# Will this change to a Trainium2 kernel pass its check?

The kernel runs 3 model parts in a row (glmedge, zamba, falcon3) on the 8 cores of one Trainium2 chip. It is written with Tile and Bass and kept as a source tree under src/, which a build step joins into one file. The check builds it, runs it in the instruction-level simulator with the race detector on, and compares the outputs with a reference. The source before the change passes.

## The change

~~~diff
--- a/src/falcon3/attend.py
+++ b/src/falcon3/attend.py
@@ -6,12 +6,13 @@
     k.pe.wait_ge(s.const_pool, consts.QM)
     k.pe.wait_ge(s.kt_dve, 8)
     k.pe.wait_ge(s.fx_dve, 13)
-    for b in range(16):
+    for i in range(4):
         for c in range(2):
-            last = k.pe.matmul(k.bank[1][0:32, 0:257], t.qm[:, c, b * 32:b * 32 + 32], t.kT[:, b, c, 0:257], start=b + c == 0, stop=b == 15 and c == 1)
+            for n in range(4):
+                last = k.pe.matmul(k.bank[1][32 * n:32 * n + 32, 0:257], t.qm[:, c, n, 32 * i:32 * i + 32], t.kT[:, 4 * n + i, c, 0:257], start=i + c == 0, stop=i == 3 and c == 1)
     last.then_inc(s.fx_pe, 1)
 def softmax(k):
-    t, s, ps, st = k.t, k.s, k.bank[1][0:32, 0:257], k.t.fstat
+    t, s, ps, st = k.t, k.s, k.bank[1][:, 0:257], k.t.fstat
     step = lambda i: i.then_inc(s.fx_dve, 1)
     k.dve.wait_ge(s.fx_pe, 3)
     step(k.dve.tensor_reduce(out=st[:, 0:1], in_=ps, axis=AX.X, op=OP.max))
@@ -25,18 +26,19 @@
     step(k.dve.tensor_scalar(out=t.fp[:, 0:257], in0=t.fp[:, 0:257], scalar1=st[:, 3:4], scalar2=None, op0=OP.mult))
 def turn(k):
     t, s = k.t, k.s
-    half, row = k.bank[1][:].bitcast(BF16), k.bank[1][:, 64:96]
+    half, row = k.bank[1].bitcast(BF16), k.bank[1][:, 128:256]
     k.pe.wait_ge(s.fx_dve, 17)
-    for i in range(2):
-        k.pe.transpose(half[:, i * 32:(i + 1) * 32], t.fp[:, i * 128:(i + 1) * 128], t.ident[0:32, 0:32])
-    k.pe.matmul(row, t.fp[:, 256:257].to_broadcast([32, 128]), t.ident[0:32, 0:32], start=True, stop=True).then_inc(s.fx_pe, 1)
+    for h in range(2):
+        k.pe.transpose(half[:, h * 128:(h + 1) * 128], t.fp[:, h * 128:(h + 1) * 128], t.ident[:])
+    k.pe.matmul(row, t.fp[:, 256:257].to_broadcast([128, 128]), t.ident[:], start=True, stop=True).then_inc(s.fx_pe, 1)
     k.dve.wait_ge(s.fx_pe, 4)
-    k.dve.tensor_copy(t.fpT[:].rearrange("p i n -> p (i n)"), half[:, 0:64]).then_inc(s.fx_dve, 1)
-    k.dve.tensor_copy(t.fpb[:], row).then_inc(s.fx_dve, 1)
+    k.dve.tensor_copy(t.fpT[:].rearrange("p h n j -> p (h n j)"), half[:, 0:256]).then_inc(s.fx_dve, 1)
+    k.dve.tensor_copy(t.fpb[:].rearrange("p n j -> p (n j)"), row).then_inc(s.fx_dve, 1)
     k.dve.wait_ge(s.fx_dve, 19)
-    wide = [128, 2, 16, 2]
-    k.dve.tensor_tensor(out=t.fnew[:], in0=t.fa[:, 6:8, :].unsqueeze(3).to_broadcast(wide),
-                        in1=t.fpb[:].rearrange("p (b g) -> p b g", g=2).unsqueeze(1).to_broadcast(wide), op=OP.mult).then_inc(s.fx_dve, 1)
+    wide = [128, 4, 4, 2]
+    for c in range(2):
+        k.dve.tensor_tensor(out=t.fnew[:, c], in0=t.fa[:, 6 + c, :].rearrange("p (n i) -> p n i", n=4).unsqueeze(3).to_broadcast(wide),
+                            in1=t.fpb[:, :, 0:8].rearrange("p n (i g) -> p n i g", g=2), op=OP.mult).then_inc(s.fx_dve, 1)
 def mix(k):
     t, s, ps = k.t, k.s, k.bank[1]
     k.pe.wait_ge(s.fx_dve, 19)
@@ -44,11 +46,12 @@
         k.pe.wait_ge(s.full[plan.V[i]], plan.FULL_V[i])
     for c in range(2):
         for b in range(16):
-            cache = stream.view(k, plan.V[b // 8], 8, 2, 256)[:, b % 8]
+            cache, i = stream.view(k, plan.V[b // 8], 8, 2, 256)[:, b % 8], 2 * (b % 4)
             for h in range(2):
-                last = k.pe.matmul(ps[:, 32 * c + 2 * b:32 * c + 2 * b + 2], cache[:, h, c * 128:(c + 1) * 128], t.fpT[:, h, 2 * b:2 * b + 2], start=h == 0, stop=h == 1)
+                last = k.pe.matmul(ps[:, 32 * c + 2 * b:32 * c + 2 * b + 2], cache[:, h, c * 128:(c + 1) * 128], t.fpT[:, h, b // 4, i:i + 2], start=h == 0, stop=h == 1)
     last.then_inc(s.fx_pe, 1)
     k.dve.wait_ge(s.fx_pe, 5)
-    k.dve.wait_ge(s.fx_dve, 20)
-    k.dve.tensor_tensor(out=t.fmT[:], in0=t.fnew[:], in1=ps[:, 0:64].rearrange("p (c b g) -> p c b g", c=2, g=2), op=OP.add).then_inc(s.fx_dve, 1)
+    k.dve.wait_ge(s.fx_dve, 21)
+    flat = lambda a: a.rearrange("p c n i g -> p (c n i g)")
+    k.dve.tensor_tensor(out=t.fmT[:].rearrange("p c b g -> p (c b g)"), in0=flat(t.fnew[:]), in1=ps[:, 0:64], op=OP.add).then_inc(s.fx_dve, 1)
 
--- a/src/falcon3/final.py
+++ b/src/falcon3/final.py
@@ -6,10 +6,10 @@
     k.dve.wait_ge(s.fin_here, 16)
     for i in range(2):
         k.dve.tensor_tensor(out=t.fsum[:, i, :], in0=two(t.fin[:, 4 * i:4 * i + 2, :]), in1=two(t.fin[:, 4 * i + 2:4 * i + 4, :]), op=OP.add).then_inc(s.fx_dve, 1)
-    k.dve.wait_ge(s.fx_dve, 24)
+    k.dve.wait_ge(s.fx_dve, 25)
     a, b = (t.fsum[:, i, :].rearrange("p (h n i) -> p n h i", h=2, n=16) for i in range(2))
     k.dve.tensor_tensor(out=t.fy[:], in0=a, in1=b, op=OP.add).then_inc(s.fx_dve, 1)
-    k.pe.wait_ge(s.fx_dve, 25)
+    k.pe.wait_ge(s.fx_dve, 26)
     k.pe.wait_ge(s.z_dve, 3)
     k.pe.wait_ge(s.fd_act, 12)
     for j, bank in enumerate(BANKS):
--- a/src/falcon3/keys.py
+++ b/src/falcon3/keys.py
@@ -5,7 +5,7 @@
     t, s, i = k.t, k.s, b // 8
     half = k.bank[1][:].bitcast(BF16)
     if b == 0:
-        k.pe.wait_ge(s.vd_dve, 1)
+        k.pe.wait_ge(s.cv_dve, 6)
     if b % 8 == 0:
         k.pe.wait_ge(s.full[plan.K[i]], plan.FULL_K[i])
     if b > 0:
--- a/src/falcon3/loads.py
+++ b/src/falcon3/loads.py
@@ -1,4 +1,4 @@
-from src.common import stream
+from src.common import exchange, stream
 from src.falcon3 import plan
 def _cache(k, slots, name, free):
     out = []
@@ -8,6 +8,7 @@
         out.append((slot, free[i], [(to[:, a:a + 4, :], of[:, a:a + 4, :]) for a in (0, 4)]))
     return out
 def keys(k):
+    k.sp.wait_ge(k.s.recv[exchange.X2][2], 16)
     return _cache(k, plan.K, "k_past", (None, (k.s.down_pe, 12)))
 def loads(k):
     s, w = k.s, lambda name: k.ins["falcon3_" + name].rearrange("(k p) c -> p k c", p=128)
--- a/src/falcon3/oproj.py
+++ b/src/falcon3/oproj.py
@@ -3,7 +3,7 @@
 from src.falcon3 import plan
 def project(k):
     t, s, ps = k.t, k.s, k.bank[1]
-    k.pe.wait_ge(s.fx_dve, 21)
+    k.pe.wait_ge(s.fx_dve, 22)
     for i in range(2):
         k.pe.wait_ge(s.full[plan.O[i]], plan.FULL_O[i])
     for n in range(16):
@@ -13,6 +13,6 @@
     k.dve.wait_ge(s.fx_pe, 6)
     four = lambda a: a.rearrange("p (r m i) -> p r m i", r=8, m=2)
     k.dve.scalar_tensor_tensor(out=four(t.part[:]), in0=t.xr[:, :, 64:96].rearrange("p r (m i) -> p r m i", m=2), scalar=0.25, in1=four(ps[:, 0:256]), op0=OP.mult, op1=OP.add).then_inc(s.fx_dve, 1)
-    k.pool.wait_ge(s.fx_dve, 22)
+    k.pool.wait_ge(s.fx_dve, 23)
     k.pool.remote_dma_broadcast_einops(t.fin[:].bitcast(I32), t.part[:].bitcast(I32), remote_sem=s.fin_here, local_sem=s.sent, repeat="R p c -> S p R c")
 
--- a/src/falcon3/plan.py
+++ b/src/falcon3/plan.py
@@ -2,14 +2,14 @@
 SCALE = 0.0625
 S5, S4 = 5 * 8192, 4 * 8192
 PLAN = [
-    ("kT", "keys", 0, [128, 16, 2, 258], BF16), ("qm", "keys", 16512, [128, 2, 544], BF16), ("yo", "keys", 0, [32, 2048], BF16),
+    ("kT", "keys", 0, [128, 16, 2, 258], BF16), ("qm", "keys", 16512, [128, 2, 4, 136], BF16), ("yo", "keys", 0, [32, 2048], BF16),
     ("m_x3", "message", 16000, [128, 8, 96], BF16), ("xr", "message", 14464, [128, 8, 96], BF16),
     ("fin", "weights", S4, [128, 8, 256], BF16),
     ("sx", "weights", S5, [128, 2, 32], BF16), ("fsq", "weights", S5 + 128, [128, 2, 32], BF16), ("fss", "weights", S5 + 256, [128, 16], F32),
     ("frs", "weights", S5 + 320, [128, 16], F32), ("fa", "weights", S5 + 384, [128, 8, 16], F32), ("ft", "weights", S5 + 896, [128, 2, 3, 16], F32),
-    ("fp", "weights", S5 + 1280, [32, 258], BF16), ("fpT", "weights", S5 + 1824, [128, 2, 32], BF16), ("fpb", "weights", S5 + 1952, [128, 32], F32),
-    ("fnew", "weights", S5 + 2080, [128, 2, 16, 2], F32), ("fmT", "weights", S5 + 2336, [128, 2, 16, 2], BF16), ("fstat", "weights", S5 + 2464, [32, 4], F32),
-    ("part", "weights", S5 + 2496, [128, 256], BF16), ("fsum", "keys", 4096, [128, 2, 512], F32), ("fy", "keys", 8192, [128, 16, 2, 16], BF16),
+    ("fp", "weights", S5 + 1280, [128, 258], BF16), ("fpT", "weights", S5 + 1824, [128, 2, 4, 32], BF16), ("fpb", "weights", S5 + 2336, [128, 4, 32], F32),
+    ("fnew", "weights", S5 + 2848, [128, 2, 4, 4, 2], F32), ("fmT", "weights", S5 + 3104, [128, 2, 16, 2], BF16), ("fstat", "weights", S5 + 3232, [128, 4], F32),
+    ("part", "weights", S5 + 3264, [128, 256], BF16), ("fsum", "keys", 4096, [128, 2, 512], F32), ("fy", "keys", 8192, [128, 16, 2, 16], BF16),
 ]
 K, V, Q, WK, WV, O = (8, 9), (3, 2), (10, 0), 11, 1, (8, 9)
 FULL_K, FULL_V, FULL_Q, FULL_WK, FULL_WV, FULL_O = (32, 64), (96, 96), (64, 96), 32, 96, (64, 96)
--- a/src/falcon3/qkv.py
+++ b/src/falcon3/qkv.py
@@ -42,7 +42,7 @@
     k.dve.wait_ge(s.fx_dve, 9)
     k.dve.wait_ge(s.kt_act, 8)
     for c, (x, op) in enumerate(((lo, OP.subtract), (hi, OP.add))):
-        q = t.qm[:, c, :].rearrange("p (b s) -> p s b", s=34)[:, 0:2, :]
+        q = t.qm[:, c].rearrange("p n (b s) -> p s (n b)", s=34)[:, 0:2, :]
         step(k.dve.scalar_tensor_tensor(out=q, in0=x[:, 0:2, :], scalar=cos, in1=t.ft[:, c, 0:2, :], op0=OP.mult, op1=op))
         step(k.dve.scalar_tensor_tensor(out=t.kT[:, :, c, 256], in0=x[:, 2, :], scalar=cos, in1=t.ft[:, c, 2, :], op0=OP.mult, op1=op))
 
--- a/src/glmedge/ffn.py
+++ b/src/glmedge/ffn.py
@@ -1,8 +1,8 @@
 from src.common import exchange, matmul, norm, stream
 from src.common.types import AF, OP
 from src.glmedge import plan
-STEPS = ((0, 0), (1, 0), (0, 1), (1, 1), (2, 0), (2, 1))
-READY = (9, 12, 18)
+STEPS = ((0, 0), (1, 0), (2, 0), (0, 1), (1, 1), (2, 1))
+READY = (12, 15, 18)
 BANKS = ((4, 6), (7, 3))
 def statistics(k, b):
     k.act.preload_act_table_set(norm.TABLE)
@@ -11,24 +11,22 @@
 def spread(k, b):
     k.pe.wait_ge(k.s.own_act, 2)
     norm.spread(k, 3 + b, 5, 3 * b + 9)
-def project(k, f):
+def project(k, f, up):
     s, (b, half) = k.s, STEPS[f]
-    if f in (0, 2):
-        for up in range(2):
-            k.pe.wait_ge(s.full[plan.WGU[half] + up], 32)
+    if f in (0, 3):
+        k.pe.wait_ge(s.full[plan.WGU[half] + up], 32)
     if f == 0:
         k.pe.wait_ge(s.att_act, 6)
     elif f == 1:
         k.pe.wait_ge(s.ss_dve, 3)
     else:
-        k.pe.wait_ge(s.ffn_dve, 3 * f - 4)
+        k.pe.wait_ge(s.ffn_dve, 3 * f - 5 + up)
     k.pe.wait_ge(s.recv[exchange.X1][b], 16)
     x, w = exchange.place(k, exchange.X1, b), stream.area(k, plan.WGU[half], 3, 2, 16, 384)
-    for up in range(2):
-        for j in range(3):
-            pairs = [(w[:, up, c, j * 128:(j + 1) * 128], x[:, c // 2, c % 2 * 128:c % 2 * 128 + 128]) for c in range(16)]
-            last = matmul.run(k, k.bank[BANKS[f % 2][up]][:, j * 128:(j + 1) * 128], pairs)
-        last.then_inc(s.ffn_pe, 1)
+    for j in range(3):
+        pairs = [(w[:, up, c, j * 128:(j + 1) * 128], x[:, c // 2, c % 2 * 128:c % 2 * 128 + 128]) for c in range(16)]
+        last = matmul.run(k, k.bank[BANKS[f % 2][up]][:, j * 128:(j + 1) * 128], pairs)
+    last.then_inc(s.ffn_pe, 1)
 def activate(k, f):
     t, s, i, (b, half) = k.t, k.s, f % 2, STEPS[f]
     three = lambda a: a.rearrange("p (j t) -> p j t", j=3)
--- a/src/glmedge/loads.py
+++ b/src/glmedge/loads.py
@@ -17,7 +17,7 @@
     to, of = stream.view(k, plan.WO, 16, 256), _w(k, "w_o").rearrange("(k p) c -> p k c", p=128)
     return [(plan.WO, None, [(to[:, a:a + 8, :], of[:, a:a + 8, :]) for a in (0, 8)])] + _columns(k, plan.WGU[0], 0)
 def late(k):
-    k.sp.wait_ge(k.s.recv[exchange.X1][1], 16)
+    k.sp.wait_ge(k.s.recv[exchange.X1][0], 16)
     out, of = _columns(k, plan.WGU[1], 1), _w(k, "w_down").rearrange("(j p) c -> p j c", p=128)
     for i, free in enumerate((None, None, (k.s.qkv_pe, 3))):
         to = stream.view(k, plan.WD[i], 2, 2048)
--- a/src/schedule.py
+++ b/src/schedule.py
@@ -17,7 +17,7 @@
     vectors.angles(k)
     stream.emit(k, loads.first(k))
     vectors.load(k)
-    for layer_loads in (loads.early, vectors.steps, loads.late, zloads.early, zloads.last, floads.keys, floads.loads, floads.last):
+    for layer_loads in (loads.early, vectors.steps, loads.late, zloads.early, floads.keys, zloads.last, floads.loads, floads.last):
         stream.emit(k, layer_loads(k))
     k.act.preload_act_table_set(norm.TABLE)
     consts.emit(k)
@@ -72,33 +72,30 @@
     oproj.project(k, 2)
     oproj.hand_over(k, 1)
     oproj.residual(k, 2)
-    ffn.statistics(k, 0)
-    ffn.project(k, 0)
-    oproj.hand_over(k, 2)
-    oproj.tell(k)
-    ffn.spread(k, 0)
-    ffn.activate(k, 0)
-    for b in (1, 2):
-        ffn.statistics(k, b)
-        ffn.project(k, b)
-        ffn.spread(k, b)
-        ffn.activate(k, b)
-    ffn.project(k, 3)
-    ffn.activate(k, 3)
+    feed(k, 0, lambda: (oproj.hand_over(k, 2), oproj.tell(k)))
+    feed(k, 1)
+    feed(k, 2)
+    feed(k, 3)
     down.project(k, 0, FRONT + REAR)
-    ffn.project(k, 4)
-    ffn.activate(k, 4)
+    feed(k, 4)
     down.project(k, 1, FRONT)
     down.add(k, 0)
     down.project(k, 1, REAR)
-    ffn.project(k, 5)
-    down.hand_over(k, 0)
-    ffn.activate(k, 5)
+    feed(k, 5, lambda: down.hand_over(k, 0))
     zprep.emit(k)
     down.project(k, 2, FRONT)
     down.add(k, 1)
     down.project(k, 2, REAR)
     down.hand_over(k, 1)
+def feed(k, f, between=lambda: None):
+    if f < 3:
+        ffn.statistics(k, f)
+    ffn.project(k, f, 0)
+    between()
+    ffn.project(k, f, 1)
+    if f < 3:
+        ffn.spread(k, f)
+    ffn.activate(k, f)
 def zamba_front(k):
     project.statistics(k, 0)
     for part in range(2):
@@ -139,36 +136,36 @@
     for i in range(4, 6):
         conv.convolve(k, i)
     link.products(k)
+    for b in range(3):
+        keys.turn(k, b)
     for r in range(3):
         link.values(k, r)
 def zamba_back(k):
     turn = lambda *which: [keys.turn(k, i) for i in which]
     for g in range(2):
         scan.fade(k, 0, g, 0)
-        turn(g)
+        turn(3 + g)
     project.gate_silu(k, 0)
     scan.mix(k, 0, 0)
     scan.mix(k, 0, 1)
     gate.emit(k, 0)
-    scan.fade(k, 1, 0, 0)
-    turn(2)
-    scan.fade(k, 1, 0, 1)
-    turn(3, 4)
+    for r in range(2):
+        scan.fade(k, 1, 0, r)
+        turn(5 + r)
     zoproj.project(k, 0, FRONT)
     gate.sums(k, 0)
     zoproj.project(k, 0, REAR)
     for b in range(3):
         outputs.arrived(k, 0, b)
-    scan.fade(k, 1, 1, 0)
-    turn(5, 6)
-    scan.fade(k, 1, 1, 1)
-    turn(7, 8)
-    project.gate(k, 2, 0)
+    for r in range(2):
+        scan.fade(k, 1, 1, r)
+        turn(7 + r)
     project.gate_silu(k, 1)
     scan.mix(k, 1, 0)
     scan.mix(k, 1, 1)
     gate.emit(k, 1)
-    project.gate(k, 2, 1)
+    for part in range(2):
+        project.gate(k, 2, part)
     project.gate_scale(k, 2)
     project.gate_silu(k, 2)
     zoproj.add(k, 0)
@@ -192,18 +189,18 @@
     gate.emit(k, 2)
     attend.scores(k)
     attend.softmax(k)
-    zoproj.add(k, 1)
     zoproj.project(k, 2, FRONT)
-    zoproj.store(k, 1)
     gate.sums(k, 2)
+    zoproj.project(k, 2, REAR)
     attend.turn(k)
-    zoproj.project(k, 2, REAR)
     attend.mix(k)
     foproj.project(k)
+    zoproj.add(k, 1)
+    zoproj.store(k, 1)
+    for b in range(2):
+        outputs.arrived(k, 1, b)
     zoproj.add(k, 2)
     zoproj.store(k, 2)
-    for b in range(2):
-        outputs.arrived(k, 1, b)
     final.emit(k)
 def run(tc, ins, outs):
     k = Kernel(tc, ins, outs)
--- a/src/zamba/gate.py
+++ b/src/zamba/gate.py
@@ -31,10 +31,10 @@
         k.pe.wait_ge(s.bc_act, 9)
         k.pe.wait_ge(s.out_act, 3)
     else:
-        k.pe.wait_ge(s.bc_act, 9 + b)
-        k.pe.wait_ge(s.x3_dve, 2 * b - 1)
+        k.pe.wait_ge(s.bc_act, 10)
+        k.pe.wait_ge(s.x3_dve, 1)
         k.pe.wait_ge(s.fx_act, 5)
-        k.pe.wait_ge(s.out_act, 1 + 2 * b)
+        k.pe.wait_ge(s.out_act, 2 + b)
     norm.partial(k, k.t.gq[:], ps)
     k.dve.wait_ge(s.ss_pe, 7 + b)
     k.dve.wait_ge(s.part_sent[(3 + b) % 2], 16 * ((3 + b) // 2))
--- a/src/zamba/link.py
+++ b/src/zamba/link.py
@@ -9,7 +9,7 @@
         k.act.wait_ge(s.lk_pe, (1, 3, 3)[r])
         k.act.activation(t.link[:, r, r * 128:], places[r], AF.Copy, scale=0.25).then_inc(s.lk_act, 1)
 def values(k, r):
-    t, s, half = k.t, k.s, k.bank[1 + r][:].bitcast(BF16)
+    t, s, half = k.t, k.s, k.bank[(0, 2, 3)[r]].bitcast(BF16)
     k.pe.wait_ge(s.cv_dve, 6)
     for b in range(4):
         last = k.pe.transpose(half[:, b * 128:(b + 1) * 128], t.uT[:, b, r * 128:(r + 1) * 128], t.ident[:])
--- a/src/zamba/loads.py
+++ b/src/zamba/loads.py
@@ -1,5 +1,5 @@
 import concourse.bass as bass
-from src.common import exchange, stream
+from src.common import stream
 from src.zamba import plan
 def _halves(k, slots, of, free):
     out = []
@@ -12,14 +12,13 @@
     u, pair = k.ins["zamba_w_u"].rearrange("(k p) c -> p k c", p=128), k.pid // 2
     to = stream.view(k, plan.PG, 16, 128)
     out = [(plan.PG, (s.oproj_pe, 3), [(to[:, :, 64 * i:64 * i + 64], u[:, :, bass.ds(pair * 64 + c, 64)]) for i, c in enumerate((4096, 4352))])]
-    out += _halves(k, plan.V, u[:, :, bass.ds(k.pid * 512, 512)], ((s.qkv_pe, 3), (s.ffn_pe, 10)))
+    out += _halves(k, plan.V, u[:, :, bass.ds(k.pid * 512, 512)], ((s.qkv_pe, 3), (s.ffn_pe, 6)))
     out += _halves(k, plan.Z, k.ins["zamba_w_z"].rearrange("(k p) c -> p k c", p=128), (None, None))
     return out
 def last(k):
-    k.sp.wait_ge(k.s.recv[exchange.X2][2], 16)
     of, out = k.ins["zamba_w_o"].rearrange("(j p) c -> p j c", p=128), []
     for i, slot in enumerate(plan.O):
         to = stream.view(k, slot, 2, 2048)
-        out.append((slot, None, [(to[:, j], of[:, 2 * i + j]) for j in range(2)]))
+        out.append((slot, (k.s.ffn_pe, 12), [(to[:, j], of[:, 2 * i + j]) for j in range(2)]))
     return out
 
--- a/src/zamba/oproj.py
+++ b/src/zamba/oproj.py
@@ -8,6 +8,7 @@
             k.pe.wait_ge(s.full[plan.O[i]], plan.FULL_O[i])
         k.pe.wait_ge(s.lk_act, 3)
     k.pe.wait_ge(s.gt_dve, 4 * b + 4)
+    k.pe.wait_ge(s.zs_dve, min(b + 2, 3))
     weights = lambda j: stream.view(k, plan.O[j // 2], 2, 2048)[:, j % 2, :]
     partial.groups(k, 3 + b, b, span, (6, 7), weights, [t.mg[:, b % 2, j, :] for j in range(4)], (s.zo_pe, s.zo_act, s.zo_dve))
     if span[-1] < 3:
@@ -24,7 +25,7 @@
     k.act.wait_ge(s.recv[exchange.ZPART][b], 16)
     norm.gathered(k, 9 + b, exchange.sums(k, exchange.ZPART, b), 4096, t.eps5)
     k.pe.wait_ge(s.recv[exchange.ZPART][b], 16)
-    k.pe.wait_ge(s.ss_dve, 7 + b)
+    k.pe.wait_ge(s.ss_dve, (7, 9, 9)[b])
     k.pe.wait_ge(s.out_act, 3 + b)
     partial.add(k, exchange.ZPART, b, ps[:, 0:256]).then_inc(s.za_pe, 1)
     norm.spread(k, 9 + b, 5, 27 + 3 * b, first=256)
@@ -35,7 +36,7 @@
     k.dve.tensor_tensor(out=t.x3[:, :, cols], in0=t.zy[:], in1=t.x2[:, :, cols], op=OP.add).then_inc(s.x3_dve, 1)
 def store(k, b):
     k.pe.wait_ge(k.s.x3_dve, 2 * b + 2)
-    k.pe.wait_ge(k.s.ss_dve, (8, 8, 9)[b])
+    k.pe.wait_ge(k.s.ss_dve, (8, 9, 9)[b])
     outputs.turn(k, 1, b, k.t.x3, k.bank[5][:])
     outputs.send(k, 1, b)
 
--- a/src/zamba/project.py
+++ b/src/zamba/project.py
@@ -47,7 +47,7 @@
         k.pe.wait_ge(s.ss_dve, 5)
         k.pe.wait_ge(s.zs_dve, b)
         if b == 2:
-            k.pe.wait_ge(s.lk_act, 3)
+            k.pe.wait_ge(s.zo_dve, 2)
     for j in (2 * part, 2 * part + 1):
         last = matmul.run(k, k.bank[7][:, j * 128:(j + 1) * 128], [(_weights(k, plan.Z, c, slice(j * 128, j * 128 + 128)), _x(k, c, b)) for c in range(16)])
     if part:
~~~

## Review

The diff moves loads, waits, banks and tile layouts across three layers. Hazards to close: the fx_dve counts, the bank handoffs, ffn_pe counts, the moved loads. Which semaphores do the ffn steps signal, and on which counts do their readers wait?

~~~text
$ cat -n src/glmedge/ffn.py | sed -n '1,44p'
1	from src.common import exchange, matmul, norm, stream
2	from src.common.types import AF, OP
3	from src.glmedge import plan
4	STEPS = ((0, 0), (1, 0), (0, 1), (1, 1), (2, 0), (2, 1))
5	READY = (9, 12, 18)
6	BANKS = ((4, 6), (7, 3))
7	def statistics(k, b):
8	    k.act.preload_act_table_set(norm.TABLE)
9	    k.act.wait_ge(k.s.recv[exchange.X1][b], 16)
10	    norm.gathered(k, 3 + b, exchange.sums(k, exchange.X1, b), 2048, k.t.eps6)
11	def spread(k, b):
12	    k.pe.wait_ge(k.s.own_act, 2)
13	    norm.spread(k, 3 + b, 5, 3 * b + 9)
14	def project(k, f):
15	    s, (b, half) = k.s, STEPS[f]
16	    if f in (0, 2):
17	        for up in range(2):
18	            k.pe.wait_ge(s.full[plan.WGU[half] + up], 32)
19	    if f == 0:
20	        k.pe.wait_ge(s.att_act, 6)
21	    elif f == 1:
22	        k.pe.wait_ge(s.ss_dve, 3)
23	    else:
24	        k.pe.wait_ge(s.ffn_dve, 3 * f - 4)
25	    k.pe.wait_ge(s.recv[exchange.X1][b], 16)
26	    x, w = exchange.place(k, exchange.X1, b), stream.area(k, plan.WGU[half], 3, 2, 16, 384)
27	    for up in range(2):
28	        for j in range(3):
29	            pairs = [(w[:, up, c, j * 128:(j + 1) * 128], x[:, c // 2, c % 2 * 128:c % 2 * 128 + 128]) for c in range(16)]
30	            last = matmul.run(k, k.bank[BANKS[f % 2][up]][:, j * 128:(j + 1) * 128], pairs)
31	        last.then_inc(s.ffn_pe, 1)
32	def activate(k, f):
33	    t, s, i, (b, half) = k.t, k.s, f % 2, STEPS[f]
34	    three = lambda a: a.rearrange("p (j t) -> p j t", j=3)
35	    bc = t.bc[:, 3 + b, :].unsqueeze(1).to_broadcast([128, 3, 128])
36	    k.dve.wait_ge(s.bc_act, 4 + b)
37	    for up, to in ((0, t.gs), (1, t.us)):
38	        k.dve.wait_ge(s.ffn_pe, 2 * f + up + 1)
39	        k.dve.tensor_tensor(out=three(to[:, i]), in0=three(k.bank[BANKS[i][up]][:, 0:384]), in1=bc, op=OP.mult).then_inc(s.ffn_dve, 1)
40	    k.act.wait_ge(s.ffn_dve, 3 * f + 1)
41	    k.act.activation(t.silu[:, i], t.gs[:, i], AF.Silu).then_inc(s.ffn_act, 1)
42	    k.dve.wait_ge(s.ffn_act, f + 1)
43	    k.dve.wait_ge(s.ffn_dve, 3 * f + 2)
44	    k.dve.tensor_tensor(out=t.hid[:, 3 * half:3 * half + 3, b * 128:(b + 1) * 128], in0=three(t.silu[:, i]), in1=three(t.us[:, i]), op=OP.mult).then_inc(s.ffn_dve, 1)
~~~

The ffn lines show gs, us and hid as counts 3f+1, 3f+2 and 3f+3 of ffn_dve, so the new wait 3f-5+up names the read of bank BANKS[f % 2][up] by step f-2, and READY (12, 15, 18) fits the new steps. Which slots does the plan of glmedge give to WGU, WD and WO?

~~~text
$ cat -n src/glmedge/plan.py | sed -n '1,16p'
1	from src.common.types import BF16, F32
2	SCALE = 0.088388348
3	PLAN = [
4	    ("x", "gather", 12384, [128, 3, 2048], BF16), ("xg", "gather", 24768, [128, 16, 384], BF16),
5	    ("xT", "state", 0, [128, 2, 384], BF16), ("xTg", "state", 1536, [128, 2, 384], F32), ("x1", "state", 4608, [128, 2, 384], F32),
6	    ("x2", "state", 7680, [128, 2, 384], BF16), ("hid", "message", 12928, [128, 6, 384], BF16),
7	    ("p", "keys", 0, [128, 6, 384], BF16), ("pT", "keys", 4608, [128, 2, 3, 384], BF16), ("junk", "keys", 9216, [128, 2048], BF16),
8	    ("cosd", "keys", 13312, [128, 3, 128], BF16), ("sind", "keys", 14080, [128, 3, 128], BF16), ("stat", "keys", 14848, [128, 4, 6], F32),
9	    ("cosT", "scratch", 0, [128, 384], F32), ("sinT", "scratch", 1536, [128, 384], F32), ("raw", "scratch", 3072, [128, 2, 3, 128], BF16),
10	    ("ra", "scratch", 5632, [128, 3, 128], F32), ("rb", "scratch", 7168, [128, 3, 128], F32), ("rot", "scratch", 8704, [128, 3, 384], BF16),
11	    ("v", "scratch", 11008, [128, 3, 128], BF16),
12	    ("gs", "scratch", 0, [128, 2, 384], F32), ("us", "scratch", 3072, [128, 2, 384], F32), ("silu", "scratch", 6144, [128, 2, 384], F32),
13	    ("sq", "scratch", 11776, [128, 2, 2, 128], BF16),
14	]
15	WKV, WQ, WO, WGU, WD = 0, 1, 2, (3, 6), (9, 10, 0)
16	FULL_WD = (32, 32, 64)
~~~

src/glmedge/plan.py puts WGU at slots 3 and 6 (line 26 of ffn.py views each as an area of 3 slots) and WD at 9, 10, 0. Which slots does zamba give to O, V, Z and PG, and with which full counts?

~~~text
$ cat -n src/zamba/plan.py | sed -n '1,19p'
1	from src.common.types import BF16, F32
2	PLAN = [
3	    ("diag", "scratch", 0, [128, 5, 4, 128], BF16), ("sz", "scratch", 2048, [128, 2, 512], BF16),
4	    ("zs", "gather", 20576, [128, 2, 512], BF16),
5	    ("skipv", "scratch", 4096, [128, 512], BF16),
6	    ("u", "scratch", 5120, [128, 5, 388], BF16), ("pz", "scratch", 5120, [128, 4, 512], BF16),
7	    ("uT", "scratch", 9216, [128, 4, 384], BF16), ("pg", "scratch", 12288, [64, 2, 384], BF16), ("link", "scratch", 13824, [128, 3, 384], BF16),
8	    ("vd", "scratch", 16128, [128, 3, 512], BF16), ("ez", "scratch", 19200, [128, 2, 512], BF16),
9	    ("ga", "state", 0, [128, 512], BF16), ("gg", "state", 1024, [128, 512], BF16), ("gq", "state", 2048, [128, 4, 128], BF16),
10	    ("zy", "state", 3072, [128, 2, 128], F32), ("nrun", "state", 4096, [128, 384], BF16), ("th", "state", 4864, [128, 512], BF16),
11	    ("dx", "state", 5888, [128, 3, 8], F32), ("dl", "state", 5984, [128, 3, 8], F32), ("dt", "state", 6080, [128, 3, 8], F32),
12	    ("dh", "state", 6176, [128, 3, 8], F32), ("da", "state", 6272, [128, 3, 8], F32), ("dr", "state", 6368, [128, 3, 8], F32),
13	    ("split", "state", 6464, [128, 2, 3, 24], BF16), ("ea", "state", 6752, [128, 8], F32), ("skip", "state", 6784, [128, 4], BF16),
14	    ("go", "state", 6816, [128, 4], BF16), ("run", "state", 6848, [128, 384], BF16),
15	    ("mg", "message", 0, [128, 2, 4, 128], BF16),
16	    ("x3", "message", 12928, [128, 2, 384], BF16),
17	]
18	PG, V, Z, O = 2, (1, 3), (4, 5), (6, 7)
19	FULL_PG, FULL_V, FULL_Z, FULL_O = 64, (64, 64), (64, 32), (64, 64)
~~~

The zamba plan gives V (1, 3), Z (4, 5), O (6, 7); step 2 is now the last half-0 step, so ffn_pe 6 covers slots 3 to 5, and ffn_pe 12 covers slots 6 and 7. Which banks, tiles and semaphores does src/zamba/oproj.py use for project, add and store?

~~~text
$ cat -n src/zamba/oproj.py | sed -n '1,40p'
1	from src.common import exchange, norm, outputs, partial, stream
2	from src.common.types import OP
3	from src.zamba import plan
4	def project(k, b, span):
5	    t, s = k.t, k.s
6	    if (b, span[0]) == (0, 0):
7	        for i in range(2):
8	            k.pe.wait_ge(s.full[plan.O[i]], plan.FULL_O[i])
9	        k.pe.wait_ge(s.lk_act, 3)
10	    k.pe.wait_ge(s.gt_dve, 4 * b + 4)
11	    weights = lambda j: stream.view(k, plan.O[j // 2], 2, 2048)[:, j % 2, :]
12	    partial.groups(k, 3 + b, b, span, (6, 7), weights, [t.mg[:, b % 2, j, :] for j in range(4)], (s.zo_pe, s.zo_act, s.zo_dve))
13	    if span[-1] < 3:
14	        return
15	    if b == 0:
16	        k.pool.wait_ge(s.credit[1], 16)
17	    k.pool.wait_ge(s.zo_act, 2 * b + 2)
18	    k.pool.wait_ge(s.zo_dve, 2 * b + 2)
19	    k.pool.wait_ge(s.ss_dve, 7 + b)
20	    exchange.send(k, exchange.ZPART, b, t.m_part[:, (3 + b) % 2], s.part_sent[(3 + b) % 2])
21	def add(k, b):
22	    t, s, cols, ps = k.t, k.s, slice(b * 128, (b + 1) * 128), k.bank[5]
23	    k.act.preload_act_table_set(norm.TABLE)
24	    k.act.wait_ge(s.recv[exchange.ZPART][b], 16)
25	    norm.gathered(k, 9 + b, exchange.sums(k, exchange.ZPART, b), 4096, t.eps5)
26	    k.pe.wait_ge(s.recv[exchange.ZPART][b], 16)
27	    k.pe.wait_ge(s.ss_dve, 7 + b)
28	    k.pe.wait_ge(s.out_act, 3 + b)
29	    partial.add(k, exchange.ZPART, b, ps[:, 0:256]).then_inc(s.za_pe, 1)
30	    norm.spread(k, 9 + b, 5, 27 + 3 * b, first=256)
31	    k.dve.wait_ge(s.bc_act, 10 + b)
32	    k.dve.wait_ge(s.x3_dve, 2 * b)
33	    k.dve.tensor_tensor(out=t.zy[:], in0=ps[:, 0:256].rearrange("p (m t) -> p m t", m=2), in1=t.bc[:, 3 + b, :].unsqueeze(1).to_broadcast([128, 2, 128]), op=OP.mult).then_inc(s.x3_dve, 1)
34	    k.dve.wait_ge(s.x3_dve, 2 * b + 1)
35	    k.dve.tensor_tensor(out=t.x3[:, :, cols], in0=t.zy[:], in1=t.x2[:, :, cols], op=OP.add).then_inc(s.x3_dve, 1)
36	def store(k, b):
37	    k.pe.wait_ge(k.s.x3_dve, 2 * b + 2)
38	    k.pe.wait_ge(k.s.ss_dve, (8, 8, 9)[b])
39	    outputs.turn(k, 1, b, k.t.x3, k.bank[5][:])
40	    outputs.send(k, 1, b)
~~~

What does src/common/partial.py wait for and increment in groups and add?

~~~text
$ cat -n src/common/partial.py | sed -n '1,27p'
1	from src.common import exchange, matmul
2	def groups(k, n, b, span, banks, weights, features, sems):
3	    pe, act, dve = sems
4	    message = k.t.m_part[:, n % 2]
5	    for q in span:
6	        i = 4 * b + q
7	        ps, before = k.bank[banks[i % len(banks)]], i - len(banks)
8	        if before >= 0:
9	            k.pe.wait_ge(act if before % 2 == 0 else dve, before // 2 + 1)
10	        for j in range(4):
11	            cols = slice((4 * q + j) * 128, (4 * q + j + 1) * 128)
12	            last = matmul.run(k, ps[:, j * 128:(j + 1) * 128], [(weights(f)[:, cols], x) for f, x in enumerate(features)])
13	        last.then_inc(pe, 1)
14	        out, of = message[:, 2 * q:2 * q + 2, 0:256], ps[:].rearrange("p (s c) -> p s c", s=2)
15	        engine = k.act if q % 2 == 0 else k.dve
16	        engine.wait_ge(pe, i + 1)
17	        if q < 2 and n >= 2:
18	            engine.wait_ge(k.s.part_sent[n % 2], 16 * (n // 2))
19	        if q % 2 == 0:
20	            k.act.copy(out, of).then_inc(act, 1)
21	        else:
22	            k.dve.tensor_copy(out, of).then_inc(dve, 1)
23	def add(k, kind, b, out):
24	    parts = exchange.place(k, kind, b)
25	    for r in range(8):
26	        last = k.pe.matmul(out, k.t.ident[:], parts[:, r, 0:256], start=r == 0, stop=r == 7)
27	    return last
~~~

Open is bank 7, shared by the output groups and project.gate: what do lk_act 3, zs_dve and zo_dve 2 order there?

~~~text
$ cat -n src/zamba/project.py | sed -n '1,73p'
1	from src.common import exchange, matmul, norm, stream
2	from src.common.types import AF, OP
3	from src.zamba import plan
4	def _weights(k, slots, c, cols):
5	    return stream.view(k, slots[c // 8], 8, 512)[:, c % 8, cols]
6	def _x(k, c, b):
7	    return exchange.place(k, exchange.X2, b)[:, c // 2, c % 2 * 128:c % 2 * 128 + 128]
8	def project(k, b, part):
9	    s = k.s
10	    if part == 0:
11	        if b == 0:
12	            k.pe.wait_ge(s.full[plan.PG], plan.FULL_PG)
13	            for i in range(2):
14	                k.pe.wait_ge(s.full[plan.V[i]], plan.FULL_V[i])
15	            k.pe.wait_ge(s.down_act, 6)
16	            k.pe.wait_ge(s.down_dve, 6)
17	        elif b == 2:
18	            k.pe.wait_ge(s.zu_dve, 2)
19	        k.pe.wait_ge(s.recv[exchange.X2][b], 16)
20	    for j in (2 * part, 2 * part + 1):
21	        matmul.run(k, k.bank[b % 2][:, j * 128:(j + 1) * 128], [(_weights(k, plan.V, c, slice(j * 128, j * 128 + 128)), _x(k, c, b)) for c in range(16)])
22	    if part:
23	        w = stream.view(k, plan.PG, 16, 128)
24	        matmul.run(k, k.bank[2 + b % 2][:, 0:128], [(w[:, c, :], _x(k, c, b)) for c in range(16)]).then_inc(s.zp_pe, 1)
25	def statistics(k, b):
26	    k.act.preload_act_table_set(norm.TABLE)
27	    k.act.wait_ge(k.s.recv[exchange.X2][b], 16)
28	    norm.gathered(k, 6 + b, exchange.sums(k, exchange.X2, b), 2048, k.t.eps5)
29	def spread(k, b):
30	    if b > 0:
31	        k.pe.wait_ge(k.s.out_act, 2)
32	    norm.spread(k, 6 + b, 5, 18 + 3 * b)
33	def scale(k, b):
34	    t, s, cols = k.t, k.s, slice(4 + b * 128, 132 + b * 128)
35	    k.dve.wait_ge(s.zc_dve, 21)
36	    k.dve.wait_ge(s.bc_act, 7 + b)
37	    k.dve.wait_ge(s.zp_pe, b + 1)
38	    k.dve.tensor_tensor(out=t.u[:, 0:4, cols], in0=k.bank[b % 2][:].rearrange("p (j t) -> p j t", j=4), in1=t.bc[:, b, :].unsqueeze(1).to_broadcast([128, 4, 128]), op=OP.mult).then_inc(s.zu_dve, 1)
39	    k.dve.tensor_tensor(out=t.u[:, 4, cols], in0=k.bank[2 + b % 2][:, 0:128], in1=t.bc[:, b, :], op=OP.mult).then_inc(s.zu_dve, 1)
40	def gate(k, b, part):
41	    s = k.s
42	    if part == 0:
43	        if b == 0:
44	            for i in range(2):
45	                k.pe.wait_ge(s.full[plan.Z[i]], plan.FULL_Z[i])
46	        k.pe.wait_ge(s.x2_dve, 4)
47	        k.pe.wait_ge(s.ss_dve, 5)
48	        k.pe.wait_ge(s.zs_dve, b)
49	        if b == 2:
50	            k.pe.wait_ge(s.lk_act, 3)
51	    for j in (2 * part, 2 * part + 1):
52	        last = matmul.run(k, k.bank[7][:, j * 128:(j + 1) * 128], [(_weights(k, plan.Z, c, slice(j * 128, j * 128 + 128)), _x(k, c, b)) for c in range(16)])
53	    if part:
54	        last.then_inc(s.z_pe, 1)
55	def gate_scale(k, b):
56	    t, s = k.t, k.s
57	    k.dve.wait_ge(s.z_pe, b + 1)
58	    k.dve.wait_ge(s.x2_dve, 9)
59	    if b == 2:
60	        k.dve.wait_ge(s.z_dve, 1)
61	    k.dve.tensor_tensor(out=t.zs[:, b % 2, :].rearrange("p (j t) -> p j t", j=4), in0=k.bank[7].rearrange("p (j t) -> p j t", j=4),
62	                        in1=t.bc[:, b, :].unsqueeze(1).to_broadcast([128, 4, 128]), op=OP.mult).then_inc(s.zs_dve, 1)
63	def gate_silu(k, b):
64	    t, s = k.t, k.s
65	    k.act.wait_ge(s.zs_dve, b + 1)
66	    k.act.wait_ge(s.cv_dve, 6)
67	    k.act.wait_ge(s.z_dve, b)
68	    k.act.activation(t.th[:], t.zs[:, b % 2, :], AF.Tanh, scale=0.5).then_inc(s.z_act, 1)
69	    k.dve.wait_ge(s.z_act, b + 1)
70	    k.dve.wait_ge(s.cv_pe, 6)
71	    if b == 2:
72	        k.dve.wait_ge(s.gt_dve, 3)
73	    k.dve.scalar_tensor_tensor(out=t.sz[:, b % 2, :], in0=t.th[:], scalar=1.0, in1=t.zs[:, b % 2, :], op0=OP.add, op1=OP.mult).then_inc(s.z_dve, 1)
~~~

Bank 7 is ordered by zo_dve 2 and zs_dve 3. Which banks do products and values in src/zamba/link.py use, before keys.turn moves ahead of values?

~~~text
$ cat -n src/zamba/link.py | sed -n '1,20p'
1	from src.common.types import AF, BF16, OP
2	def products(k):
3	    t, s = k.t, k.s
4	    k.pe.wait_ge(s.cv_dve, 2)
5	    places = [k.bank[6][:, 0:384], k.bank[7][:, 0:256], k.bank[7][:, 256:384]]
6	    for r in range(3):
7	        k.pe.matmul(places[r], t.pg[:, 0, r * 128:(r + 1) * 128], t.pg[:, 1, r * 128:], start=True, stop=True).then_inc(s.lk_pe, 1)
8	    for r in range(3):
9	        k.act.wait_ge(s.lk_pe, (1, 3, 3)[r])
10	        k.act.activation(t.link[:, r, r * 128:], places[r], AF.Copy, scale=0.25).then_inc(s.lk_act, 1)
11	def values(k, r):
12	    t, s, half = k.t, k.s, k.bank[1 + r][:].bitcast(BF16)
13	    k.pe.wait_ge(s.cv_dve, 6)
14	    for b in range(4):
15	        last = k.pe.transpose(half[:, b * 128:(b + 1) * 128], t.uT[:, b, r * 128:(r + 1) * 128], t.ident[:])
16	    last.then_inc(s.vd_pe, 1)
17	    k.dve.wait_ge(s.vd_pe, r + 1)
18	    k.dve.wait_ge(s.dt_dve, 6)
19	    k.dve.tensor_tensor(out=t.vd[:, r, :].rearrange("p (h e) -> p h e", e=64), in0=half[:, 0:512].rearrange("p (h e) -> p h e", e=64),
20	                        in1=t.dh[:, r, :].unsqueeze(2).to_broadcast([128, 8, 64]), op=OP.mult).then_inc(s.vd_dve, 1)
~~~

Which banks do fade and mix in src/zamba/scan.py use, and with which waits on vd_dve?

~~~text
$ cat -n src/zamba/scan.py | sed -n '1,48p'
1	from src.common import consts
2	from src.common.types import AF, OP
3	def tile(b, g, r):
4	    return (b + 1) * (b + g) + r
5	def group_of(q):
6	    b = 0 if q < 2 else 1 if q < 6 else 2
7	    return 2 * b + (q - b * (b + 1)) // (b + 1)
8	def fade(k, b, g, r):
9	    t, s, q = k.t, k.s, tile(b, g, r)
10	    ps, cols, row = k.bank[2 + q % 2], slice(b * 128, b * 128 + 128), slice(r * 128, r * 128 + 128)
11	    if q == 0:
12	        k.pe.wait_ge(s.run_act, 2)
13	        k.pe.wait_ge(s.const_pool, consts.PICK)
14	    if q < 2:
15	        k.pe.wait_ge(s.vd_dve, 2 + q)
16	    else:
17	        k.pe.wait_ge(s.fd_act, q - 1)
18	    for i in range(4):
19	        pick, out = t.pick[:, 4 * g + i, :], ps[:, i * 128:(i + 1) * 128]
20	        k.pe.matmul(out, pick, t.run[:, cols], start=True, stop=False)
21	        last = k.pe.matmul(out, t.nrun[:, row], pick, start=False, stop=r < b)
22	        if r == b:
23	            last = k.pe.matmul(out, t.ident[:], t.maskT[:], start=False, stop=True)
24	    last.then_inc(s.fd_pe, 1)
25	    k.act.wait_ge(s.fd_pe, q + 1)
26	    k.act.wait_ge(s.fd_dve, max(q - 1, 0))
27	    k.act.activation(t.ez[:, q % 2, :], ps[:], AF.Exp).then_inc(s.fd_act, 1)
28	    k.dve.wait_ge(s.fd_act, q + 1)
29	    k.dve.wait_ge(s.lk_act, 3)
30	    if q < 4:
31	        k.dve.wait_ge(s.cv_pe, 6)
32	    else:
33	        k.dve.wait_ge(s.mx_pe, group_of(q - 4) + 1)
34	    k.dve.tensor_tensor(out=t.pz[:, q % 4, :].rearrange("p (i t) -> p i t", i=4), in0=t.ez[:, q % 2, :].rearrange("p (i t) -> p i t", i=4),
35	                        in1=t.link[:, r, cols].unsqueeze(1).to_broadcast([128, 4, 128]), op=OP.mult).then_inc(s.fd_dve, 1)
36	def mix(k, b, g):
37	    t, s = k.t, k.s
38	    if g == 0:
39	        k.pe.wait_ge(s.vd_dve, 3)
40	        if b > 0:
41	            k.pe.wait_ge(s.gt_dve, 4 * b - 2)
42	    k.pe.wait_ge(s.fd_dve, tile(b, g, b) + 1)
43	    for i in range(4):
44	        h = 4 * g + i
45	        out = k.bank[4][64 * (h % 2):64 * (h % 2) + 64, h // 2 * 128:h // 2 * 128 + 128]
46	        for r in range(b + 1):
47	            last = k.pe.matmul(out, t.vd[:, r, h * 64:(h + 1) * 64], t.pz[:, tile(b, g, r) % 4, i * 128:(i + 1) * 128], start=r == 0, stop=r == b)
48	    last.then_inc(s.mx_pe, 1)
~~~

Which banks and counts does src/zamba/conv.py use, so that cv_dve 6 can be read as an order for bank 1?

~~~text
$ cat -n src/zamba/conv.py | sed -n '1,25p'
1	from src.common.types import AF, OP
2	def convolve(k, i):
3	    t, s = k.t, k.s
4	    k.pe.wait_ge(s.zu_dve, 6)
5	    k.pe.wait_ge(s.ss_dve, 6)
6	    if i == 1:
7	        k.pe.wait_ge(s.zs_dve, 2)
8	    if i < 2:
9	        q = slice(64 * i, 64 * i + 64)
10	        ps = k.bank[6 + i][0:64, 0:384]
11	        steps = [(t.diag[q, 4, j, q], t.u[q, 4, 1 + j:385 + j]) for j in range(4)]
12	    else:
13	        ps = k.bank[i - 2][:, 0:384]
14	        steps = [(t.diag[:, i - 2, j, :], t.u[:, i - 2, 1 + j:385 + j]) for j in range(4)]
15	    for j, (lhsT, rhs) in enumerate(steps):
16	        last = k.pe.matmul(ps, lhsT, rhs, start=j == 0, stop=j == 3)
17	    last.then_inc(s.cv_pe, 1)
18	    th = t.th[0:ps.shape[0], 0:384]
19	    k.act.wait_ge(s.cv_pe, i + 1)
20	    k.act.wait_ge(s.cv_dve, i)
21	    k.act.activation(th, ps, AF.Tanh, scale=0.5).then_inc(s.cv_act, 1)
22	    k.dve.wait_ge(s.cv_act, i + 1)
23	    k.dve.wait_ge(s.ss_pe, 6)
24	    out = t.pg[:, i, :] if i < 2 else t.uT[:, i - 2, :]
25	    k.dve.scalar_tensor_tensor(out=out, in0=th, scalar=1.0, in1=ps, op0=OP.add, op1=OP.mult).then_inc(s.cv_dve, 1)
~~~

The lines show banks 0, 2, 3 for values with fades at vd_dve 2 and 3, and bank 1 after cv_dve 6. Who clears qm, which softmax steps read fstat and fp, and are there waits on fx_dve 14 or higher outside the changed ones?

~~~text
$ grep -rnE '\.qm|st\[|fstat|fp\[:|fx_dve, (1[3-9]|2)|QM' src
src/common/consts.py:8:IDENT, PERM, TRI, MASKS, PICK, QM = 10, 12, 3, 5, 9, 10
src/common/consts.py:39:    made(pool.memset(t.qm[:], 0.0))
src/falcon3/final.py:9:    k.dve.wait_ge(s.fx_dve, 24)
src/falcon3/final.py:12:    k.pe.wait_ge(s.fx_dve, 25)
src/falcon3/plan.py:11:    ("fnew", "weights", S5 + 2080, [128, 2, 16, 2], F32), ("fmT", "weights", S5 + 2336, [128, 2, 16, 2], BF16), ("fstat", "weights", S5 + 2464, [32, 4], F32),
src/falcon3/attend.py:6:    k.pe.wait_ge(s.const_pool, consts.QM)
src/falcon3/attend.py:8:    k.pe.wait_ge(s.fx_dve, 13)
src/falcon3/attend.py:11:            last = k.pe.matmul(k.bank[1][0:32, 0:257], t.qm[:, c, b * 32:b * 32 + 32], t.kT[:, b, c, 0:257], start=b + c == 0, stop=b == 15 and c == 1)
src/falcon3/attend.py:14:    t, s, ps, st = k.t, k.s, k.bank[1][0:32, 0:257], k.t.fstat
src/falcon3/attend.py:17:    step(k.dve.tensor_reduce(out=st[:, 0:1], in_=ps, axis=AX.X, op=OP.max))
src/falcon3/attend.py:18:    k.dve.wait_ge(s.fx_dve, 14)
src/falcon3/attend.py:19:    step(k.dve.tensor_scalar(out=st[:, 1:2], in0=st[:, 0:1], scalar1=-plan.SCALE, scalar2=None, op0=OP.mult))
src/falcon3/attend.py:20:    k.act.wait_ge(s.fx_dve, 15)
src/falcon3/attend.py:21:    k.act.activation(t.fp[:, 0:257], ps, AF.Exp, bias=st[:, 1:2], scale=plan.SCALE, accum_out=st[:, 2:3]).then_inc(s.fx_act, 1)
src/falcon3/attend.py:23:    step(k.dve.reciprocal(st[:, 3:4], st[:, 2:3]))
src/falcon3/attend.py:24:    k.dve.wait_ge(s.fx_dve, 16)
src/falcon3/attend.py:25:    step(k.dve.tensor_scalar(out=t.fp[:, 0:257], in0=t.fp[:, 0:257], scalar1=st[:, 3:4], scalar2=None, op0=OP.mult))
src/falcon3/attend.py:29:    k.pe.wait_ge(s.fx_dve, 17)
src/falcon3/attend.py:31:        k.pe.transpose(half[:, i * 32:(i + 1) * 32], t.fp[:, i * 128:(i + 1) * 128], t.ident[0:32, 0:32])
src/falcon3/attend.py:32:    k.pe.matmul(row, t.fp[:, 256:257].to_broadcast([32, 128]), t.ident[0:32, 0:32], start=True, stop=True).then_inc(s.fx_pe, 1)
src/falcon3/attend.py:36:    k.dve.wait_ge(s.fx_dve, 19)
src/falcon3/attend.py:42:    k.pe.wait_ge(s.fx_dve, 19)
src/falcon3/attend.py:52:    k.dve.wait_ge(s.fx_dve, 20)
src/falcon3/qkv.py:45:        q = t.qm[:, c, :].rearrange("p (b s) -> p s b", s=34)[:, 0:2, :]
src/falcon3/oproj.py:6:    k.pe.wait_ge(s.fx_dve, 21)
src/falcon3/oproj.py:16:    k.pool.wait_ge(s.fx_dve, 22)
~~~

Which bank does the hand_over of src/glmedge/oproj.py use, now that it stands between the two halves of ffn step 0?

~~~text
$ cat -n src/glmedge/oproj.py | sed -n '1,42p'
1	from src.common import exchange, matmul, norm, stream, vectors
2	from src.common.types import AF, OP
3	from src.glmedge import plan
4	def bank(k, b):
5	    return k.bank[3 - b % 2]
6	def _squares(k, b):
7	    return k.t.sq[:, b % 2]
8	def project(k, b):
9	    s, w = k.s, stream.view(k, plan.WO, 16, 256)
10	    if b == 0:
11	        k.pe.wait_ge(s.full[plan.WO], 32)
12	    k.pe.wait_ge(s.v_act, (2, 3, 3)[b])
13	    if b == 2:
14	        k.pe.wait_ge(s.ss_dve, 1)
15	    k.pe.wait_ge(s.recv[exchange.MIX][b], 16)
16	    heads = exchange.place(k, exchange.MIX, b)
17	    for m in range(2):
18	        pairs = [(w[:, c, m * 128:(m + 1) * 128], heads[:, c // 2, c % 2 * 128:c % 2 * 128 + 128]) for c in range(16)]
19	        last = matmul.run(k, bank(k, b)[:, m * 128:(m + 1) * 128], pairs)
20	    last.then_inc(s.oproj_pe, 1)
21	def residual(k, b):
22	    t, s, cols, ps = k.t, k.s, slice(b * 128, (b + 1) * 128), bank(k, b)
23	    k.dve.wait_ge(s.own_pool, 2)
24	    k.dve.wait_ge(s.oproj_pe, b + 1)
25	    for m in range(2):
26	        k.dve.scalar_tensor_tensor(out=t.m_x1[:, b, m * 128:(m + 1) * 128], in0=ps[:, m * 128:(m + 1) * 128], scalar=t.vec[:, vectors.GM + m:vectors.GM + m + 1],
27	                                   in1=t.xTg[:, m, cols], op0=OP.mult, op1=OP.add).then_inc(s.oproj_dve, 1)
28	    k.dve.tensor_tensor(out=t.x1[:, :, cols], in0=ps[:, 0:256].rearrange("p (m t) -> p m t", m=2), in1=t.xT[:, :, cols], op=OP.add).then_inc(s.oproj_dve, 1)
29	    k.act.wait_ge(s.oproj_dve, 3 * b + 3)
30	    if b == 2:
31	        k.act.wait_ge(s.ss_pe, 1)
32	    k.act.activation(_squares(k, b), t.x1[:, :, cols], AF.Square).then_inc(s.oproj_act, 1)
33	def hand_over(k, b):
34	    s, ps = k.s, bank(k, b)
35	    k.pe.wait_ge(s.oproj_act, b + 1)
36	    norm.partial(k, _squares(k, b), ps[:, 256:257])
37	    norm.attach(k, b + 1, ps[:, 256:257], k.t.m_x1[:, b, 256:])
38	    k.pool.wait_ge(s.ss_dve, b + 1)
39	    exchange.send(k, exchange.X1, b, k.t.m_x1[:, b, :], s.sent)
40	def tell(k):
41	    k.pool.wait_ge(k.s.oproj_pe, 3)
42	    exchange.tell(k, 0, exchange.MIX)
~~~

hand_over of block 2 uses bank 3; ffn step 1, which also writes bank 3, waits for ss_dve 3. What do the pages of docs say of the start flag, its reach over partitions, and of matmul outputs that begin at partition 32, 64 or 96?

~~~text
$ grep -rnE 'start=|start flag|tile_position|quadrant|base.partition|accumulation group|start partition' docs
(library or docs, not printed)
~~~

The docs hits, docs/trainium-docs/engines/06-advanced-details.md line 154 and 01-tensor-engine.md lines 431 and 432, say that on TRN2 start clears the written bits in the bank that holds the output, for the 32-partition quadrants written, and that with column tiles of 32 the output slice begins at 0, 32, 64 or 96, which picks the tile. The exchange places, the qkv banks and the merge of (n b) were not opened. Does the changed kernel pass the check?

## Verdict

1. ffn: from step 2 on, step f writes bank f%2 pairs after ffn_dve 3f-5+up, the read by step f-2 (ffn.py 39). READY 12, 15, 18 names hid of steps 3, 4, 5. hand_over(2) uses bank 3, which step 1 takes after ss_dve 3.
2. Slots: half 0 (3 to 5) ends at step 2, ffn_pe 6; half 1 at 12. The X2[2] wait now stands before the K load, ahead of zamba O in the same queue.
3. Bank 1: the turn waits cv_dve 6. Values use 0, 2, 3; fades wait vd_dve 2 and 3. Bank 7: gate 2 waits zo_dve 2, output groups wait zs_dve 2 or 3.
4. Scores, the heaviest risk: query b=4n+i lies at 136n+34i, row 32n+2i, the other columns are memset. Start acts per quadrant, so four interleaved groups stay apart. fpT, fpb and fnew index the same rows.
5. Tiles end at S5+3776, without overlap. fx_dve: fnew 20, 21; fmT 22; part 23; fsum 24, 25; fy 26, and waits match.
6. Open: exchange places, qkv banks and the (n b) merge; 136 is 4 times 34, so it likely merges.

Forecast: passes.

## The check

~~~text
tile_stack_glmedge_zamba_falcon3.py: 40 modules, 1545 lines
Relative error of output 0 in the simulator: 4.443e-03
Relative error of output 1 in the simulator: 6.790e-03
Relative error of output 2 in the simulator: 7.848e-03
1 passed
~~~

## What the pass rests on

The check passed with three relative errors below 8e-03. The turns of keys 0 to 2 now come after the convolutions and link.products, ahead of link.values, and write bank 1, which conv step 3 (i - 2 = 1) used; its reader on the vector engine signals cv_dve. Does the check fail when the wait for cv_dve 6 in src/falcon3/keys.py is taken away?

The wait of the tensor engine for cv_dve 6 stands between the last read of bank 1 by convolution step 3 (ACT tanh, then the DVE multiply that signals cv_dve 4) and the first key transpose into bank 1. On the tensor engine ahead of it, link.products waits only for cv_dve 2, and the wait for full of the K slot concerns a load. Without it the transpose should write bank 1 while the convolution result is still to be read, a data race.

~~~diff
--- a/src/falcon3/keys.py
+++ b/src/falcon3/keys.py
@@ -5,7 +5,7 @@
     t, s, i = k.t, k.s, b // 8
     half = k.bank[1][:].bitcast(BF16)
     if b == 0:
-        k.pe.wait_ge(s.cv_dve, 6)
+        pass
     if b % 8 == 0:
         k.pe.wait_ge(s.full[plan.K[i]], plan.FULL_K[i])
     if b > 0:
~~~

The race detector should stop the run with a RaceCondition on PSUM bank 1, between the key transpose of the tensor engine and a read by ACT or DVE in convolution step 3.

~~~text
tile_stack_glmedge_zamba_falcon3.py: 40 modules, 1545 lines
E   concourse.bass_interp.WorkerRaceCondition: Worker process crashed during simulation: 1 (exit code 1), 2 (exit code 1), 3 (exit code 1), 4 (exit code 1), 5 (exit code 1), 6 (exit code 1), 7 (exit code 1)
E   Worker 1 raised bass_rust.PsumBankConflict: PSUM bank conflict (core 0): Activation READ(psum) and the earlier PE WRITE(psum) both use PSUM bank 1, partitions 0-31, and nothing orders them: the earlier instruction is PE instruction #1826 and engine Activation is only synchronized with PE instructions through #1805. Two engines may not access one 2048-byte PSUM bank within the same 32-partition quadrant at the same time, reads included and whether or not their bytes overlap (here partitions 0-127 on PE and 0-127 on Activation): the bank is one single-ported RAM per partition and the hardware does not arbitrate. On trn2 the NEFF runs to completion and NRT reports TRAINIUM_NC_ERROR_TYPE_PSUM_COLLISION (NRT_EXEC_COMPLETED_WITH_ERR, code 1004), a colliding read can return corrupted data and a colliding Activation or DVE write is mostly dropped; measured for every pairing of a PE write, an Activation read or write and a DVE read or write in one block, clean across quadrants and across banks. Order the two with a semaphore wait, or put them on different banks. (neuron-cc's scheduler fen
E   Prior Instruction I-2901 :  PE Matmult out=[dt.bfloat16@psum_set+1408:[[8192, 128], [1, 128]]] in=[dt.bfloat16@timed_kernel/ident_101_set:[[128, 128], [1, 128]], dt.bfloat16@timed_kernel/weights_133_set+33152:[[45056, 128], [1, 128]]] start_tensor_calc=True stop_tensor_calc=True is_transpose=True tile_size=(128, 128) tile_position=(0, 0)  update:S[kt_pe]++1 layer=timed_kernel
E   Current Instruction I-2848 : ACT Activation wait:S[cv_dve]>=3 out=[dt.bfloat16@timed_kernel/th_176_set:[[512, 128], [1, 384]]] in=[dt.float32@psum_set+512:[[4096, 128], [1, 384]], 0, 0.5, 0] func=ActivationFunctionType.Tanh  update:S[cv_act]++1 layer=timed_kernel
E   Prior WRITE AP: PhysicalAccessPattern(ap=[[8192, 128], [1, 128]], offset=1408, dtype=dt.bfloat16, dynamic_ap_info=None, memref='psum', memsetref='psum_set', shape_register=None, bass_ap=None)
E   Current READ AP: PhysicalAccessPattern(ap=[[4096, 128], [1, 384]], offset=512, dtype=dt.float32, dynamic_ap_info=None, memref='psum', memsetref='psum_set', shape_register=None, bass_ap=None)
E   Prior Instruction Traceback:
E     File "test_sim_stack_glmedge_zamba_falcon3.py", line 1161, in test_tile_stack_glmedge_zamba_falcon3
E       _rtest()
E     File "test_sim_stack_glmedge_zamba_falcon3.py", line 867, in test_tile_stack_glmedge_zamba_falcon3
E       _ret = tile_stack_glmedge_zamba_falcon3_kernel(tc, ins, outs)
E     File "src/main.py:16, in tile_stack_glmedge_zamba_falcon3_kernel
E       schedule__run(tc, ins, outs)
E     File "src/schedule.py:212, in schedule__run
E       schedule__zamba_front(k)
E     File "src/schedule.py:140, in schedule__zamba_front
E       falcon3_keys__turn(k, b)
E     File "src/falcon3/keys.py:16, in falcon3_keys__turn
E       last = k.pe.transpose(half[:, (2 * c + h) * 128:(2 * c + h + 1) * 128], cache[:, h, c * 128:(c + 1) * 128], t.ident[:])
E   Current Instruction Traceback:
E     File "test_sim_stack_glmedge_zamba_falcon3.py", line 1161, in test_tile_stack_glmedge_zamba_falcon3
E       _rtest()
E     File "test_sim_stack_glmedge_zamba_falcon3.py", line 867, in test_tile_stack_glmedge_zamba_falcon3
E       _ret = tile_stack_glmedge_zamba_falcon3_kernel(tc, ins, outs)
E     File "src/main.py:16, in tile_stack_glmedge_zamba_falcon3_kernel
E       schedule__run(tc, ins, outs)
E     File "src/schedule.py:212, in schedule__run
E       schedule__zamba_front(k)
E     File "src/schedule.py:134, in schedule__zamba_front
E       zamba_conv__convolve(k, i)
E     File "src/zamba/conv.py:21, in zamba_conv__convolve
E       k.act.activation(th, ps, common_types__AF.Tanh, scale=0.5).then_inc(s.cv_act, 1)
E   (The other workers' errors are in this exception's `raised`, and on stderr.)
1 failed
~~~

## Why

In the changed kernel, keys.turn(0) to keys.turn(2) run before link.values and write PSUM bank 1, which convolution step 3 in src/zamba/conv.py also uses. The wait for cv_dve 6 in src/falcon3/keys.py puts the first key transpose after that step's Tanh and multiply. Taking only this wait away ended the run with PsumBankConflict on bank 1, between a key transpose and the Tanh. The other changed waits, the slot loads, the four-quadrant scores and the fx_dve counts were not isolated by any run.

In these versions the key transposes into bank 1 held when they came after cv_dve 6, awaited directly or, before the change, by link.values ahead of vd_dve 1, and failed with neither.

Read before the verdict: src/glmedge/ffn.py:1-44, src/glmedge/plan.py:1-16, src/zamba/plan.py:1-19, src/zamba/oproj.py:1-40, src/common/partial.py:1-27, src/zamba/project.py:1-73, src/zamba/link.py:1-20, src/zamba/scan.py:1-48, src/zamba/conv.py:1-25, src/glmedge/oproj.py:1-42.
